# Will this change to a Trainium2 kernel pass its check?

The kernel runs 4 model parts in a row (aimv2, gmlpb, mamba370, rnnt) on the 8 cores of one Trainium2 chip. It is written with Tile and Bass and kept as a source tree under src/, which a build step joins into one file. The check builds it, runs it in the instruction-level simulator with the race detector on, and compares the outputs with a reference. The source before the change passes.

## The change

~~~diff
--- a/src/rnnt/last.py
+++ b/src/rnnt/last.py
@@ -5,7 +5,7 @@
 from src.rnnt.drive import drive
 from src.rnnt.loads import biases
 from src.rnnt.loop import loop
-from src.rnnt.mlp import mlp
+from src.rnnt.mlp import mlp, residual, statistics
 def last(k):
     nc = k.nc
     with section(k, "last"):
@@ -25,10 +25,16 @@
         k.pool.hold(nc.vector, padded)
         k.stream.issue("rup0")
         k.stream.issue("rdn0")
+        half = []
         rest = Feed(own.w_out(k, 1, gained, lambda: None, k.bank[1]))
-        end = loop(k, ready, rest)
-        rest.drain()
-        k.stream.issue("rdn1")
+        def between(i):
+            if rest.take(2) < 2:
+                k.stream.issue("rdn1")
+            if i == 6:
+                half.append(residual(k, 0, k.dve.n))
+            if i == 7:
+                statistics(k, 0, half[0])
+        end = loop(k, ready, between)
         nc.scalar.preload_act_table_set(LN_EXP)
         end = mlp(k, end)
         finished(k, "y3", (k.dve, end))
--- a/src/rnnt/loop.py
+++ b/src/rnnt/loop.py
@@ -1,24 +1,25 @@
 from src.common.dims import A, ACT, ALU, BF16, SEQ, STEPS
-BANKS = ((4, 5), (2, 3))
+R, N, Z, TURN = 4, 5, 2, 6
+BACK = ((R, 1), (N, 0), (Z, 2))
+DRIVE = ((R, 0, 0), (N, 1, 128), (Z, 2, 0))
+def mm(k, out, lhsT, rhs, start, stop=False):
+    return k.nc.tensor.matmul(out, lhsT, rhs, start=start, stop=stop, skip_group_check=True)
 def turn(k, slot, src, ready):
     nc, pe, dve = k.nc, k.pe, k.dve
     dve.hold(nc.tensor, ready)
-    pt = k.bank[6][:].bitcast(BF16)
+    pt = k.bank[TURN][:].bitcast(BF16)
     pe.hold(nc.vector, pe(nc.tensor.transpose(pt[:, 0:128], src, k["ident"][:])))
     c = dve(nc.vector.tensor_copy(k["trT"][:, slot, :], pt[:, 0:128]))
     if slot:
         view = pt[:, 0:128].rearrange("p (g b) -> p g b", g=4)[:, :, 0:SEQ]
         dve(nc.vector.tensor_copy(k["trC"][:, :, SEQ * (slot - 1):SEQ * slot], view))
     return c
-def drive_part(k, i):
-    a, z = (k.bank[b] for b in BANKS[i % 2])
-    for g in range(4):
-        mm(k, a[32 * g:32 * g + 32, 128:384], k["sel"][0:A, i, :], k["drive"][:, 0:2, 128 * g:128 * g + 128], True)
-    for g in range(4):
-        mm(k, z[32 * g:32 * g + 32, 0:128], k["sel"][0:A, i, :], k["drive"][:, 2, 128 * g:128 * g + 128], True)
-def mm(k, out, lhsT, rhs, start, stop=False):
-    return k.nc.tensor.matmul(out, lhsT, rhs, start=start, stop=stop, skip_group_check=True)
-def loop(k, ready, feed):
+def drive_part(k, i, free):
+    for (bank, gate, lo), (lane, c) in zip(DRIVE, free):
+        lane.hold(k.nc.tensor, c)
+        for g in range(4):
+            mm(k, k.bank[bank][32 * g:32 * g + 32, lo:lo + 128], k["sel"][0:A, i, :], k["drive"][:, gate, 128 * g:128 * g + 128], True)
+def loop(k, ready, between):
     nc, pe, act, dve = k.nc, k.pe, k.act, k.dve
     state = [k["state0"], k["state1"]]
     hb, rg, zg, ng, rn, rn2, zh, omz, nt = (k[n] for n in ("hb", "rg", "zg", "ng", "rn", "rn2", "zh", "omz", "nt"))
@@ -27,26 +28,30 @@
     for lane, c in ready:
         lane.hold(nc.tensor, c)
     k.stream.ready(nc.tensor, "rback0", "rback1")
-    drive_part(k, 0)
+    drive_part(k, 0, [(dve, 0)] * 3)
     for i in range(STEPS):
-        a, z = (k.bank[b] for b in BANKS[i % 2])
         old, new = state[i % 2], state[1 - i % 2]
         dve.hold(nc.tensor, flipped)
-        for bank, cols, gates in ((a, slice(0, 256), slice(0, 2)), (z, slice(0, 128), 2)):
+        done = {}
+        for bank, gate in BACK:
             for kt in range(4):
                 for g in range(4):
-                    w = k[f"rback{kt // 2}"][:, kt % 2, gates, 128 * g:128 * g + 128]
-                    last = mm(k, bank[32 * g:32 * g + 32, cols], k["trT"][:, i, 32 * kt:32 * kt + 32], w, False, kt == 3)
-            pe.hold(nc.scalar, pe(last))
-            act(nc.scalar.activation((rg if bank is a else zg)[:], bank[:, 128:256] if bank is a else bank[:, 0:128], ACT.Sigmoid))
+                    w = k[f"rback{kt // 2}"][:, kt % 2, gate, 128 * g:128 * g + 128]
+                    last = mm(k, k.bank[bank][32 * g:32 * g + 32, 0:128], k["trT"][:, i, 32 * kt:32 * kt + 32], w, False, kt == 3)
+            done[bank] = pe(last)
+        pe.hold(nc.scalar, done[R])
+        r_read = act(nc.scalar.activation(rg[:], k.bank[R][:, 0:128], ACT.Sigmoid))
+        pe.hold(nc.scalar, done[Z])
+        z_read = act(nc.scalar.activation(zg[:], k.bank[Z][:, 0:128], ACT.Sigmoid))
+        act.hold(nc.vector, r_read)
+        pe.hold(nc.vector, done[N])
+        dve(nc.vector.tensor_tensor(rn[:], rg[:], k.bank[N][:, 0:128], ALU.mult))
+        dve.hold(nc.vector)
+        n_read = dve(nc.vector.tensor_tensor(rn2[:], rn[:], k.bank[N][:, 128:256], ALU.add))
         if i + 1 < STEPS:
-            drive_part(k, i + 1)
-        feed.take(2)
-        act.hold(nc.vector, act.n - 1)
-        dve(nc.vector.tensor_tensor(rn[:], rg[:], a[:, 0:128], ALU.mult))
-        dve.hold(nc.vector)
-        dve.hold(nc.scalar, dve(nc.vector.tensor_tensor(rn2[:], rn[:], a[:, 256:384], ALU.add)))
-        act.hold(nc.vector, act.n)
+            drive_part(k, i + 1, [(act, r_read), (dve, n_read), (act, z_read)])
+        dve.hold(nc.scalar, n_read)
+        act.hold(nc.vector, z_read)
         act(nc.scalar.activation(ng[:], rn2[:], ACT.Tanh))
         dve(nc.vector.tensor_tensor(zh[:], zg[:], old[:], ALU.mult))
         dve(nc.vector.tensor_scalar(omz[:], zg[:], -1.0, 1.0, ALU.mult, ALU.add))
@@ -56,6 +61,7 @@
         dve.hold(nc.vector)
         c = dve(nc.vector.tensor_tensor(hb[:], nt[:], zh[:], ALU.add))
         dve(nc.vector.tensor_tensor(new[:], nt[:], zh[:], ALU.add))
+        between(i)
         flipped = turn(k, i + 1, hb[:], c)
     for h in range(2):
         k.stream.release(f"rback{h}", pe, pe.n)
--- a/src/rnnt/mlp.py
+++ b/src/rnnt/mlp.py
@@ -3,12 +3,13 @@
 from src.common.vectors import column
 from src.rnnt.loop import mm
 HALF = 30
+BANK = (7, 0)
 def residual(k, h, ready):
     k.dve.hold(k.nc.tensor, ready)
     k.stream.ready(k.nc.tensor, "rwo")
     for kt in range(-1, 4):
         for j in range(4):
-            out, cols = k.bank[2 * h][32 * j:32 * j + 32, 0:128], slice(128 * j, 128 * j + 128)
+            out, cols = k.bank[BANK[h]][32 * j:32 * j + 32, 0:128], slice(128 * j, 128 * j + 128)
             if kt < 0:
                 last = mm(k, out, k["ident"][0:64, HALF * h:HALF * h + 32], k["y2"][:, cols], True)
             else:
@@ -17,7 +18,7 @@
 def statistics(k, h, count):
     nc, dve, x3, st = k.nc, k.dve, k["x3"], k["rstats"]
     k.pe.hold(nc.vector, count)
-    dve(nc.vector.tensor_tensor(x3[:, h, :], k.bank[2 * h][:, 0:128], k["bo"][:], ALU.add))
+    dve(nc.vector.tensor_tensor(x3[:, h, :], k.bank[BANK[h]][:, 0:128], k["bo"][:], ALU.add))
     dve.hold(nc.vector)
     dve(nc.vector.bn_stats(st[:, 8 + 6 * h:14 + 6 * h], x3[:, h, :]))
     dve.hold(nc.vector)
@@ -92,7 +93,6 @@
     dve.hold(nc.vector)
     return dve(nc.vector.tensor_tensor(k["y3"][:], bank[:, 0:256].rearrange("p (h f) -> p h f", h=2), k["x3"][:], ALU.add))
 def mlp(k, ready):
-    for h in range(2):
-        statistics(k, h, residual(k, h, ready))
+    statistics(k, 1, residual(k, 1, ready))
     return down(k, up(k, norm(k)))
 
~~~

## Review

The diff moves the bank use of loop.py to banks 4, 5, 2 and 6 and puts residual and statistics of half 0 inside the loop through between. The first hunk is in src/rnnt/last.py. Which tiles, feeds, stream issues and waits does the whole of last.py set up around the loop?

~~~text
$ cat -n src/rnnt/last.py | sed -n '1,60p'
1	from src.common.dims import LN_EXP, SIGMOID
2	from src.common.feed import Feed
3	from src.common.section import behind, finished, section
4	from src.mamba370 import own
5	from src.rnnt.drive import drive
6	from src.rnnt.loads import biases
7	from src.rnnt.loop import loop
8	from src.rnnt.mlp import mlp
9	def last(k):
10	    nc = k.nc
11	    with section(k, "last"):
12	        rows = biases(k, k.io[2])
13	        padded = k.pool(nc.gpsimd.memset(k["trC"][:], 0.0))
14	        nc.scalar.preload_act_table_set(LN_EXP)
15	        gained, squared = own.gains_out(k)
16	        first = Feed(own.w_out(k, 0, gained, lambda: k.act.hold(nc.vector, scale), k.bank[0]))
17	        first.take(4)
18	        scale = own.sums(k, squared, k.bank[1])
19	        nc.scalar.preload_act_table_set(SIGMOID)
20	        first.drain()
21	        ready = k.dve.n
22	        k.io[2].hold(nc.tensor, rows)
23	        ready = drive(k, ready)
24	        k.io[2].hold(nc.vector, rows)
25	        k.pool.hold(nc.vector, padded)
26	        k.stream.issue("rup0")
27	        k.stream.issue("rdn0")
28	        rest = Feed(own.w_out(k, 1, gained, lambda: None, k.bank[1]))
29	        end = loop(k, ready, rest)
30	        rest.drain()
31	        k.stream.issue("rdn1")
32	        nc.scalar.preload_act_table_set(LN_EXP)
33	        end = mlp(k, end)
34	        finished(k, "y3", (k.dve, end))
35	        behind(k)
~~~

last.py showed rest is a Feed over own.w_out with bank 1, drained after loop before rdn1 and mlp; the change drops the drain and issues rdn1 whenever take(2) is below 2. Lines 16 and 28 of last.py lead to own.w_out. How many steps does it yield, and which engines, banks and tiles does each touch?

~~~text
$ cat -n src/mamba370/own.py | sed -n '1,60p'
1	from src.common.dims import AB, ACT, ALU
2	from src.common.flips import flip, flip_out
3	from src.common.norms import rstd
4	from src.common.section import finished
5	from src.common.vectors import column
6	from src.mamba370.config import INNER
7	def norm_in(k, ready, bank):
8	    nc, dve, act, y, st = k.nc, k.dve, k.act, k["y1"], k["mstats"]
9	    dve.hold(nc.vector, ready)
10	    c = dve(nc.vector.scalar_tensor_tensor(k["mjunk"][:], y[0:AB, :], 1 / 512, y[0:AB, :], ALU.mult, ALU.mult, accum_out=st[0:AB, 0:1]))
11	    act.hold(nc.vector, rstd(k, st[0:AB, 1:2], st[0:AB, 0:1], [(dve, c)]))
12	    c = dve(nc.vector.tensor_scalar(k["hn"][:], y[0:AB, :], st[0:AB, 1:2], None, ALU.mult))
13	    dve.hold(nc.tensor, c)
14	    view, c = flip(k, bank, k["hn"][:], AB, 4)
15	    return flip_out(k, k["send4"][:], view, c)
16	def gains_out(k):
17	    nc, m, g = k.nc, k["recv5"][:].rearrange("p c f l -> p (c f) l"), column(k, "mamba370_g_o", 16)
18	    gained = [k.dve(nc.vector.tensor_tensor(k["mg"][:, q:q + 8], m[:, q:q + 8], g[:, q:q + 8].unsqueeze(2).to_broadcast([128, 8, AB]), ALU.mult)) for q in (0, 8)]
19	    return gained, k.act(nc.scalar.activation(k["sq"][:], m, ACT.Square))
20	def sums(k, squared, bank):
21	    nc, pe, st = k.nc, k.pe, k["mstats"]
22	    k.act.hold(nc.tensor, squared)
23	    for q in range(16):
24	        last = nc.tensor.matmul(bank[0:AB, 0:1], k["sq"][:, q, :], k["ones"][:, 0:1], start=q == 0, stop=q == 15)
25	    c = pe(last)
26	    pe.hold(nc.vector, c)
27	    c = k.dve(nc.vector.tensor_scalar(st[0:AB, 4:5], bank[0:AB, 0:1], 1 / INNER, None, ALU.mult))
28	    return rstd(k, st[0:AB, 5:6], st[0:AB, 4:5], [(k.dve, c)])
29	def w_out(k, n, gained, scale, bank):
30	    nc, pe = k.nc, k.pe
31	    for q in range(16):
32	        if q % 8 == 0:
33	            k.dve.hold(nc.tensor, gained[q // 8])
34	            k.stream.ready(nc.tensor, f"mwo{n}{q // 8}")
35	        last = nc.tensor.matmul(bank[0:AB, :], k["mg"][:, q, :], k[f"mwo{n}{q // 8}"][:, q % 8, :], start=q == 0, stop=q == 15)
36	        if q == 15:
37	            c = pe(last)
38	            for h in range(2):
39	                k.stream.release(f"mwo{n}{h}", pe, c)
40	            pe.hold(nc.vector, c)
41	            scale()
42	            c = k.dve(nc.vector.scalar_tensor_tensor(k["y2"][:, 512 * n:512 * n + 512], bank[0:AB, :], k["mstats"][0:AB, 5:6], k["y1"][0:AB, :], ALU.mult, ALU.add))
43	            finished(k, "y2", (k.dve, c))
44	        if q % 2:
45	            yield
~~~

The diff makes between test the return value of rest.take(2), from the class Feed that last.py imports at line 2. What does take return, how does drain differ, and what do dims.py's STEPS and SEQ and the section helpers under src/common say?

~~~text
$ grep -rnE 'def |return|next\(|STEPS|SEQ|yield|class |for |if |taken|count' src/common
src/common/section.py:3:def section(k, name):
src/common/section.py:4:    for lane in k.lanes:
src/common/section.py:9:        yield
src/common/section.py:10:        ends = [(lane, lane.n) for lane in k.lanes if lane.n and lane not in k.loose]
src/common/section.py:11:        for tensor_name, tensor in k.used.items():
src/common/section.py:12:            for lane, count in k.early.get(tensor_name, ends):
src/common/section.py:13:                done.setdefault((lane.sem, count), []).append(tensor[:])
src/common/section.py:14:        for lane in k.lanes:
src/common/section.py:15:            if lane.n:
src/common/section.py:18:def finished(k, names, *at):
src/common/section.py:19:    for n in [names] if isinstance(names, str) else names:
src/common/section.py:21:def behind(k):
src/common/section.py:25:    if k.pool.n:
src/common/kit.py:4:class Banks:
src/common/kit.py:5:    def __init__(self, k):
src/common/kit.py:7:    def __getitem__(self, b):
src/common/kit.py:8:        if isinstance(b, slice):
src/common/kit.py:9:            return [self[i] for i in range(8)[b]]
src/common/kit.py:10:        if self.k.used is not None:
src/common/kit.py:12:        return self.k.arena.bank[b]
src/common/kit.py:13:class Kit:
src/common/kit.py:14:    def __init__(self, tc, ins, outs, plans):
src/common/kit.py:16:        self.ins, self.outs = {n: t[:] for n, t in ins.items()}, [o[:] for o in outs]
src/common/kit.py:19:        self.plan = {n: p for plan in plans for n, p in plan.items()}
src/common/kit.py:22:        self.pe, self.act, self.dve, self.pool = self.engine_lanes = [Lane(tc, n) for n in ("pe", "act", "dve", "pool")]
src/common/kit.py:23:        self.io = [Lane(tc, f"io{i}") for i in range(16)]
src/common/kit.py:26:    def place(self, name, offset, shape, dtype=BF16):
src/common/kit.py:28:        if self.used is not None:
src/common/kit.py:30:        return t
src/common/kit.py:31:    def __getitem__(self, name):
src/common/kit.py:32:        if name not in self.kept:
src/common/kit.py:33:            return self.place(name, *self.plan[name])
src/common/kit.py:34:        if self.used is not None:
src/common/kit.py:36:        return self.kept[name]
src/common/outputs.py:2:from src.common.dims import A, AB, ABC, BF16, CORES, D, SEQ
src/common/outputs.py:3:def on_first(k):
src/common/outputs.py:4:    return k.tc.If(k.core == 0)
src/common/outputs.py:5:def gather(k, *sources):
src/common/outputs.py:6:    out = [k.nc.dram_tensor(name, [CORES, *t.shape], BF16) for name, t in sources]
src/common/outputs.py:7:    exchange.send(k, *[(g[:], t, "R p f -> S R p f") for g, (_, t) in zip(out, sources)])
(161 lines in all)
~~~

own.w_out yields at odd q, eight times for 16 q, reads mg and the mwo tiles, and writes y2 from its bank, bank[1] for rest; the grep did not reach Feed or dims.py. Open from the diff: residual of half 0 running early. Which tiles, columns, banks and waits does mlp.py use?

~~~text
$ cat -n src/rnnt/mlp.py | sed -n '1,80p'
1	from src.common.dims import ACT, ALU, BF16
2	from src.common.norms import rstd
3	from src.common.vectors import column
4	from src.rnnt.loop import mm
5	HALF = 30
6	def residual(k, h, ready):
7	    k.dve.hold(k.nc.tensor, ready)
8	    k.stream.ready(k.nc.tensor, "rwo")
9	    for kt in range(-1, 4):
10	        for j in range(4):
11	            out, cols = k.bank[2 * h][32 * j:32 * j + 32, 0:128], slice(128 * j, 128 * j + 128)
12	            if kt < 0:
13	                last = mm(k, out, k["ident"][0:64, HALF * h:HALF * h + 32], k["y2"][:, cols], True)
14	            else:
15	                last = mm(k, out, k["trC"][:, kt, HALF * h:HALF * h + 32], k["rwo"][:, kt, cols], False, kt == 3)
16	    return k.pe(last)
17	def statistics(k, h, count):
18	    nc, dve, x3, st = k.nc, k.dve, k["x3"], k["rstats"]
19	    k.pe.hold(nc.vector, count)
20	    dve(nc.vector.tensor_tensor(x3[:, h, :], k.bank[2 * h][:, 0:128], k["bo"][:], ALU.add))
21	    dve.hold(nc.vector)
22	    dve(nc.vector.bn_stats(st[:, 8 + 6 * h:14 + 6 * h], x3[:, h, :]))
23	    dve.hold(nc.vector)
24	    return dve(nc.vector.bn_aggr(st[:, 2 * h:2 * h + 2], st[:, 8 + 6 * h:14 + 6 * h]))
25	def norm(k):
26	    nc, pe, act, dve, st = k.nc, k.pe, k.act, k.dve, k["rstats"]
27	    rows = st[:, 0:4].rearrange("p (h s) -> p s h", s=2)
28	    mean, spread = st[:, 4:6], st[:, 6:8]
29	    dve.hold(nc.tensor)
30	    c = pe(nc.tensor.matmul(k.bank[1][:, 0:2], k["fold4"][:], rows[:, 0], start=True, stop=True))
31	    pe.hold(nc.vector, c)
32	    dve(nc.vector.tensor_copy(mean, k.bank[1][:, 0:2]))
33	    dve.hold(nc.vector)
34	    dve(nc.vector.tensor_tensor(spread, rows[:, 0], mean, ALU.subtract))
35	    dve.hold(nc.vector)
36	    dve(nc.vector.tensor_tensor(spread, spread, spread, ALU.mult))
37	    dve.hold(nc.vector)
38	    dve.hold(nc.tensor, dve(nc.vector.tensor_tensor(spread, spread, rows[:, 1], ALU.add)))
39	    c = pe(nc.tensor.matmul(k.bank[1][:, 0:2], k["fold4"][:], spread, start=True, stop=True))
40	    act.hold(nc.vector, rstd(k, st[:, 20:22], k.bank[1][:, 0:2], [(pe, c)]))
41	    for h in range(2):
42	        last = nc.vector.tensor_scalar(k["rhn"][:, h, :], k["x3"][:, h, :], st[:, 4 + h:5 + h], st[:, 20 + h:21 + h], ALU.subtract, ALU.mult)
43	    dve.hold(nc.tensor, dve(last))
44	    ps = k.bank[7][:].bitcast(BF16)
45	    for h in range(2):
46	        last = nc.tensor.transpose(ps[:, 128 * h:128 * h + 128], k["rhn"][:, h, :], k["ident"][:])
47	    pe.hold(nc.vector, pe(last))
48	    g, b = column(k, "rnnt_g_m", 4), column(k, "rnnt_b_m", 4)
49	    view = ps[:, 0:256].rearrange("p (h j t) -> p j h t", h=2, j=4)
50	    for j in range(4):
51	        last = nc.vector.tensor_scalar(k["rhT"][:, j], view[:, j], g[:, j:j + 1], b[:, j:j + 1], ALU.mult, ALU.add)
52	    return dve(last)
53	def up(k, ready):
54	    nc, pe, act, dve, bias = k.nc, k.pe, k.act, k.dve, column(k, "rnnt_b_mup", 16)
55	    dve.hold(nc.tensor, ready)
56	    k.stream.ready(nc.tensor, "rup0", "rup1", "rdn0", "rdn1")
57	    done = []
58	    for g in range(4):
59	        bank = k.bank[2 + g]
60	        for i in range(4):
61	            f = 4 * g + i
62	            for kt in range(4):
63	                last = nc.tensor.matmul(bank[:, 64 * i:64 * i + 64], k[f"rup{f // 8}"][:, kt, 128 * (f % 8):128 * (f % 8) + 128], k["rhT"][:, kt], start=kt == 0, stop=kt == 3)
64	        c = pe(last)
65	        out = k["rhid"][:, 4 * g:4 * g + 4, :]
66	        if g % 2:
67	            pe.hold(nc.vector, c)
68	            dve.hold(nc.vector)
69	            dve(nc.vector.tensor_tensor(k["rtmp"][:], bank[:, 0:256].rearrange("p (i t) -> p i t", i=4), bias[:, 4 * g:4 * g + 4].unsqueeze(2).to_broadcast([128, 4, 64]), ALU.add))
70	            dve.hold(nc.vector)
71	            done.append((dve, dve(nc.vector.tensor_scalar(out, k["rtmp"][:], 0.0, None, ALU.max))))
72	        else:
73	            pe.hold(nc.scalar, c)
74	            for i in range(4):
75	                last = nc.scalar.activation(out[:, i], bank[:, 64 * i:64 * i + 64], ACT.Relu, bias=bias[:, 4 * g + i:4 * g + i + 1])
76	            done.append((act, act(last)))
77	    return done
78	def down(k, done):
79	    nc, pe, dve, bank = k.nc, k.pe, k.dve, k.bank[6]
80	    dve(nc.vector.tensor_tensor(k["x3"][:], k["x3"][:], k["bmd"][:].unsqueeze(1).to_broadcast([128, 2, 128]), ALU.add))
~~~

The file src/common/feed.py is named by the import at last.py line 2, and the earlier grep was cut before it. What do take and drain return, and how often can rdn1 be issued by repeated short takes?

~~~text
$ grep -rnE . src/common/feed.py
1:class Feed:
2:    def __init__(self, *pieces):
3:        self.queue = list(pieces)
4:    def add(self, *pieces):
5:        self.queue += pieces
6:    def take(self, n=1):
7:        for i in range(n):
8:            while self.queue:
9:                try:
10:                    next(self.queue[0])
11:                    break
12:                except StopIteration:
13:                    self.queue.pop(0)
14:            else:
15:                return i
16:        return n
17:    def drain(self):
18:        while self.take():
19:            pass
20:def warm(k, bank, n, columns=512):
21:    for _ in range(n):
22:        last = k.nc.tensor.matmul(bank[:, 0:columns], k["ones"][:], k["ones"][:, 0:1].to_broadcast([128, columns]), start=True, stop=True)
23:    return k.pe(last)
~~~

The diff names rwo, rdn1, rback, x3, rstats, trC, bo and y2, and own.py showed mg and mwo. Where in src are these streams and tiles planned, placed, issued and released, and what is STEPS?

~~~text
$ grep -rnE '"(rwo|rdn[01]|rup[01]|rback[01]|x3|rstats|trC|bo|y2|mg|state[01]|drive|rg)"|rwo|rdn|^STEPS|STEPS =|def issue|def ready|def release' src
src/schedule.py:44:    y2, = outputs.gather(k, ("y2_all", k["y2"][:]))
src/common/dims.py:6:STEPS, SEQ = 10, 6
src/common/stream.py:25:    def issue(self, upto):
src/common/stream.py:34:    def ready(self, engine, *names):
src/common/stream.py:38:    def release(self, name, lane, count, last=True):
src/mamba370/plan.py:35:    "mg": (W + 24576, [128, 16, AB], BF16),
src/mamba370/plan.py:37:    "y2": (W + 22528, [AB, DIM], BF16),
src/mamba370/own.py:18:    gained = [k.dve(nc.vector.tensor_tensor(k["mg"][:, q:q + 8], m[:, q:q + 8], g[:, q:q + 8].unsqueeze(2).to_broadcast([128, 8, AB]), ALU.mult)) for q in (0, 8)]
src/mamba370/own.py:35:        last = nc.tensor.matmul(bank[0:AB, :], k["mg"][:, q, :], k[f"mwo{n}{q // 8}"][:, q % 8, :], start=q == 0, stop=q == 15)
src/mamba370/own.py:42:            c = k.dve(nc.vector.scalar_tensor_tensor(k["y2"][:, 512 * n:512 * n + 512], bank[0:AB, :], k["mstats"][0:AB, 5:6], k["y1"][0:AB, :], ALU.mult, ALU.add))
src/mamba370/own.py:43:            finished(k, "y2", (k.dve, c))
src/rnnt/drive.py:5:    xT, out = k["rxT"], k["drive"]
src/rnnt/drive.py:7:    view, c = flip(k, k.bank[7], k["y2"][0:A, 0:512], A, 4)
src/rnnt/last.py:13:        padded = k.pool(nc.gpsimd.memset(k["trC"][:], 0.0))
src/rnnt/last.py:26:        k.stream.issue("rup0")
src/rnnt/last.py:27:        k.stream.issue("rdn0")
src/rnnt/last.py:31:        k.stream.issue("rdn1")
src/rnnt/loop.py:11:        dve(nc.vector.tensor_copy(k["trC"][:, :, SEQ * (slot - 1):SEQ * slot], view))
src/rnnt/loop.py:16:        mm(k, a[32 * g:32 * g + 32, 128:384], k["sel"][0:A, i, :], k["drive"][:, 0:2, 128 * g:128 * g + 128], True)
src/rnnt/loop.py:18:        mm(k, z[32 * g:32 * g + 32, 0:128], k["sel"][0:A, i, :], k["drive"][:, 2, 128 * g:128 * g + 128], True)
src/rnnt/loop.py:23:    state = [k["state0"], k["state1"]]
src/rnnt/loop.py:24:    hb, rg, zg, ng, rn, rn2, zh, omz, nt = (k[n] for n in ("hb", "rg", "zg", "ng", "rn", "rn2", "zh", "omz", "nt"))
src/rnnt/loop.py:29:    k.stream.ready(nc.tensor, "rback0", "rback1")
src/rnnt/mlp.py:8:    k.stream.ready(k.nc.tensor, "rwo")
src/rnnt/mlp.py:13:                last = mm(k, out, k["ident"][0:64, HALF * h:HALF * h + 32], k["y2"][:, cols], True)
src/rnnt/mlp.py:15:                last = mm(k, out, k["trC"][:, kt, HALF * h:HALF * h + 32], k["rwo"][:, kt, cols], False, kt == 3)
src/rnnt/mlp.py:18:    nc, dve, x3, st = k.nc, k.dve, k["x3"], k["rstats"]
src/rnnt/mlp.py:20:    dve(nc.vector.tensor_tensor(x3[:, h, :], k.bank[2 * h][:, 0:128], k["bo"][:], ALU.add))
src/rnnt/mlp.py:26:    nc, pe, act, dve, st = k.nc, k.pe, k.act, k.dve, k["rstats"]
src/rnnt/mlp.py:42:        last = nc.vector.tensor_scalar(k["rhn"][:, h, :], k["x3"][:, h, :], st[:, 4 + h:5 + h], st[:, 20 + h:21 + h], ALU.subtract, ALU.mult)
src/rnnt/mlp.py:56:    k.stream.ready(nc.tensor, "rup0", "rup1", "rdn0", "rdn1")
src/rnnt/mlp.py:80:    dve(nc.vector.tensor_tensor(k["x3"][:], k["x3"][:], k["bmd"][:].unsqueeze(1).to_broadcast([128, 2, 128]), ALU.add))
src/rnnt/mlp.py:86:                last = mm(k, bank[32 * j:32 * j + 32, 128 * h:128 * h + 128], k["rhid"][:, f, 32 * h:32 * h + 32], k[f"rdn{f // 8}"][:, f % 8, 128 * j:128 * j + 128],
src/rnnt/mlp.py:89:    for name in ("rwo", "rup0", "rup1", "rdn0", "rdn1"):
src/rnnt/mlp.py:93:    return dve(nc.vector.tensor_tensor(k["y3"][:], bank[:, 0:256].rearrange("p (h f) -> p h f", h=2), k["x3"][:], ALU.add))
src/rnnt/plan.py:7:    "drive": (W + 42272, [A, 3, DIM], BF16),
src/rnnt/plan.py:9:    "state0": (W + 48160, [128, 128], F32),
src/rnnt/plan.py:10:    "state1": (W + 48672, [128, 128], F32),
src/rnnt/plan.py:12:    **{n: (W + 49440 + 512 * i, [128, 128], F32) for i, n in enumerate(("rg", "zg", "ng", "rn", "rn2", "zh", "omz", "nt"))},
src/rnnt/plan.py:13:    "trC": (W + 53536, [128, 4, 64], BF16),
(46 lines in all)
~~~

feed.py shows take returns 0 once spent, so with STEPS 10 and eight yields rdn1 can be issued for i from 4 to 9, six times. mlp.py shows bank 7 and rdn1 later. From the grep, stream.py lines 25 to 38: is a repeated issue harmless, and what do issue, ready and release wait on?

~~~text
$ cat -n src/common/stream.py | sed -n '1,60p'
1	from src.common.arena import RING, SLOT, SLOTS
2	from src.common.lanes import Lane
3	from src.common.section import finished
4	class Stream:
5	    def __init__(self, k, loads, slots):
6	        self.k, self.loads, self.next = k, loads, 0
7	        self.lane = [Lane(k.tc, f"slot{s}") for s in range(SLOTS)]
8	        self.slot = {load[0]: s for load, s in zip(loads, slots, strict=True)}
9	        self.holder, self.freed = {}, set()
10	        self.credit, self.arrival = {}, {}
11	        k.lanes += self.lane
12	        k.loose |= set(self.lane)
13	    def restart(self):
14	        self.credit, self.arrival = {}, {}
15	    def take(self, engine):
16	        name, shape, _ = self.loads[self.next]
17	        s = self.slot[name]
18	        old = self.holder.get(s)
19	        assert old is None or old in self.freed, f"{name} would overwrite {old}, which is still in use"
20	        for lane, count in self.credit.pop(s, ()):
21	            lane.hold(engine, count)
22	        self.holder[s] = name
23	        self.next += 1
24	        return self.k.place(name, RING + SLOT * s, shape)
25	    def issue(self, upto):
26	        k = self.k
27	        while upto not in self.holder.values() or self.holder[self.slot[upto]] != upto:
28	            name, _, parts = self.loads[self.next]
29	            t, lane = self.take(k.nc.sync), self.lane[self.slot[name]]
30	            for where, src in parts(k):
31	                lane.dma(k.nc.sync.dma_start(out=t[where], in_=src))
32	            self.arrival[name] = lane.n
33	            finished(k, name, (lane, lane.n))
34	    def ready(self, engine, *names):
35	        for name in names:
36	            if name in self.arrival:
37	                self.lane[self.slot[name]].hold(engine, self.arrival[name])
38	    def release(self, name, lane, count, last=True):
39	        s = self.slot[name]
40	        arrived = [(self.lane[s], self.arrival[name])] if name in self.arrival else []
41	        finished(self.k, name, *arrived, (lane, count))
42	        if last:
43	            self.credit[s] = ((lane, count),)
44	            self.freed.add(name)
~~~

The same grep placed trC, state0, drive and rg in src/rnnt/plan.py, and no plan line for rdn1 or x3 was among the 40 lines printed of 46. At which offsets do x3, rstats, bo and the loop tiles lie?

~~~text
$ cat -n src/rnnt/plan.py | sed -n '1,50p'
1	from src.common.arena import WORK as W
2	from src.common.dims import A, BF16, F32, STEPS
3	from src.rnnt.config import DIM, GATES
4	PLAN = {
5	    "rrow": (W + 16896, [1, GATES], BF16),
6	    "rxT": (W + 41760, [128, 4, A], BF16),
7	    "drive": (W + 42272, [A, 3, DIM], BF16),
8	    "trT": (W + 45344, [128, STEPS + 1, 128], BF16),
9	    "state0": (W + 48160, [128, 128], F32),
10	    "state1": (W + 48672, [128, 128], F32),
11	    "hb": (W + 49184, [128, 128], BF16),
12	    **{n: (W + 49440 + 512 * i, [128, 128], F32) for i, n in enumerate(("rg", "zg", "ng", "rn", "rn2", "zh", "omz", "nt"))},
13	    "trC": (W + 53536, [128, 4, 64], BF16),
14	    "bo": (W + 19968, [128, 128], BF16),
15	    "bmd": (W + 20224, [128, 128], BF16),
16	    "x3": (W + 54048, [128, 2, 128], F32),
17	    "rhn": (W + 55072, [128, 2, 128], BF16),
18	    "rhT": (W + 55584, [128, 4, 64], BF16),
19	    "rtmp": (W + 56096, [128, 4, 64], F32),
20	    "rhid": (W + 57120, [128, 16, 64], BF16),
21	    "y3": (W + 59168, [128, 2, 128], BF16),
22	    "rstats": (W + 59680, [128, 24], F32),
23	}
~~~

The grep showed drive.py line 7 flipping y2 through bank 7, which residual of half 0 now writes, and loop.py reads the tile drive. Which reads of bank 7 and of the other banks does drive.py leave outstanding, and what does it return as ready?

~~~text
$ cat -n src/rnnt/drive.py | sed -n '1,30p'
1	from src.common.dims import A
2	from src.common.flips import flip, flip_out
3	def drive(k, ready):
4	    nc, pe, act, dve = k.nc, k.pe, k.act, k.dve
5	    xT, out = k["rxT"], k["drive"]
6	    dve.hold(nc.tensor, ready)
7	    view, c = flip(k, k.bank[7], k["y2"][0:A, 0:512], A, 4)
8	    dve.hold(nc.tensor, flip_out(k, xT[:], view, c))
9	    for i, gate in enumerate((0, 2, 1)):
10	        ps = k.bank[2 + i]
11	        k.stream.ready(nc.tensor, "rin0", "rin1")
12	        for kt in range(4):
13	            nc.tensor.matmul(ps[0:A, :], xT[:, kt, :], k[f"rin{kt // 2}"][:, kt % 2, gate, :], start=kt == 0, stop=False)
14	        c = pe(nc.tensor.matmul(ps[0:A, :], k["ones"][0:1, 0:A], k["rrow"][:, 512 * gate:512 * gate + 512], start=False, stop=True))
15	        if i == 1:
16	            pe.hold(nc.vector, c)
17	            dve(nc.vector.tensor_copy(out[:, i, :], ps[0:A, :]))
18	        else:
19	            pe.hold(nc.scalar, c)
20	            act(nc.scalar.copy(out[:, i, :], ps[0:A, :]))
21	    for h in range(2):
22	        k.stream.release(f"rin{h}", pe, c)
23	    return [(dve, dve.n), (act, act.n)]
~~~

stream.issue takes a name called upto, and the grep showed schedule.py line 44 gathering y2. In which order does schedule.py list the streamed weights, and who runs before and after the section last?

~~~text
$ cat -n src/schedule.py | sed -n '1,60p'
1	from src.aimv2 import loads as aimv2_loads
2	from src.aimv2.attention import attention
3	from src.aimv2.dense import dense
4	from src.common import exchange, outputs, vectors
5	from src.common.dims import AB, ABC
6	from src.common.section import section
7	from src.gmlpb import loads as gmlpb_loads
8	from src.gmlpb.dense_out import dense_out
9	from src.gmlpb.spatial import spatial
10	from src.mamba370 import loads as mamba_loads
11	from src.mamba370.sequence import sequence
12	from src.rnnt.last import last
13	from src.rnnt import loads as rnnt_loads
14	LOADS = [*gmlpb_loads.POSITION, *aimv2_loads.FIRST, *mamba_loads.W_IN, *aimv2_loads.DOWN[0], *gmlpb_loads.W_IN, *gmlpb_loads.W_OUT,
15	         *aimv2_loads.DOWN[1], *mamba_loads.W_OUT[0], *rnnt_loads.GATES, *mamba_loads.W_OUT[1], *rnnt_loads.DENSE]
16	SLOT = [*range(14), 1,
17	        0, 2, 3,
18	        4, 5, 6,
19	        7, 8, 9, 10, 11,
20	        12, 13, 1,
21	        0, 2,
22	        7, 8, 9, 10,
23	        11, 3,
24	        7, 8, 0, 2, 11]
25	def run(k):
26	    outs = k.outs
27	    attention(k)
28	    turn = "R e S t -> S e R t"
29	    exchange.send(k, (k["recv1a"][:], k["send1a"][:], turn), (k["recv1b"][:], k["send1b"][:], turn))
30	    with section(k, "vectors"):
31	        vectors.turn(k, k.bank[4:6])
32	    dense(k)
33	    exchange.send(k, (k["recv2"][:], k["gvn"][:].rearrange("p (s f) -> p s f", s=8), "R t S f -> S t R f"))
34	    spatial(k)
35	    exchange.send(k, (k["recv3"][:], k["send3"][:], "R f S q t -> S f R q t"))
36	    dense_out(k)
37	    exchange.send(k, (k["recv4"][:], k["send4"][:], "R p q l -> S p R q l"))
38	    y1, = outputs.gather(k, ("y1_all", k["y1"][:]))
39	    sequence(k)
40	    exchange.send(k, (k["recv5"][:], k["send5"][:], "R p S f l -> S p R f l"))
41	    first, rest = outputs.gather(k, ("y0_first", k["y0_0"][:]), ("y0_rest", k["y0_1"][:]))
42	    last(k)
43	    outputs.store(k, outs[1], y1, ABC)
44	    y2, = outputs.gather(k, ("y2_all", k["y2"][:]))
45	    outputs.store(k, outs[0], first, ABC)
46	    outputs.store_last(k, outs[0], rest)
47	    outputs.store(k, outs[2], y2, AB)
48	    outputs.store_halves(k, outs[3], outputs.gather_halves(k, k["y3"]))
~~~

stream.py shows issue stops when rdn1 already holds its slot, so repeats are harmless; plan.py puts x3 at W + 54048, after trC; drive.py ends with dve and act counts. From plan.py: who else is placed from W + 50000 up, and what do the unseen loop.py tail lines return?

~~~text
$ grep -rnE 'W \+ 5[0-9]{4}|act\.hold\(nc\.vector, act\.n|return (flipped|dve\.n)|nt\[:\], |return c$' src
src/aimv2/plan.py:22:    "mixn": (W + 50176, [128, 4, 128], BF16),
src/aimv2/plan.py:41:    "xo_0": (W + 59136, [ABC, DIM], BF16),
src/aimv2/attend.py:68:        return c
src/aimv2/gate_up.py:42:    return dve.n
src/common/consts.py:25:    return c
src/gmlpb/plan.py:13:    "gxn": (W + 50976, [ABC, DIM], BF16),
src/gmlpb/plan.py:14:    "ghT": (W + 52000, [128, 4, ABC], BF16),
src/gmlpb/plan.py:15:    "gstats": (W + 52768, [ABC, 32], F32),
src/gmlpb/plan.py:16:    "gv": (W + 52896, [ABC, HALF], F32),
src/gmlpb/plan.py:17:    "send3": (W + 52896, [ABC, CORES, 2, ABC], BF16),
src/gmlpb/plan.py:18:    "prod": (W + 55968, [ABC, 16, ABC], BF16),
src/gmlpb/plan.py:19:    "gvn": (W + 59040, [ABC, HALF], BF16),
src/mamba370/plan.py:19:    "th1": (W + 50944, [128, T], BF16),
src/mamba370/plan.py:20:    "runc": (W + 51968, [128, 4, 4], F32),
src/mamba370/plan.py:21:    "dtc": (W + 52032, [128, 4, 4], F32),
src/mamba370/plan.py:22:    "vd": (W + 52096, [128, 4, 4, 64], BF16),
src/mamba370/plan.py:23:    "gtd": (W + 54144, [128, 4, 128], BF16),
src/mamba370/plan.py:24:    "gto": (W + 55168, [128, 768], BF16),
src/mamba370/plan.py:25:    "fdd0": (W + 56704, [128, 4, 128], BF16),
src/mamba370/plan.py:26:    "fdo0": (W + 57728, [128, 768], BF16),
src/mamba370/plan.py:29:    "dg": (W + 59264, [128, 4, 128], F32),
src/mamba370/steps.py:17:    return c
src/rnnt/loop.py:12:    return c
src/rnnt/loop.py:45:        act.hold(nc.vector, act.n - 1)
src/rnnt/loop.py:49:        act.hold(nc.vector, act.n)
src/rnnt/loop.py:55:        dve(nc.vector.tensor_tensor(nt[:], ng[:], omz[:], ALU.mult))
src/rnnt/loop.py:57:        c = dve(nc.vector.tensor_tensor(hb[:], nt[:], zh[:], ALU.add))
src/rnnt/loop.py:58:        dve(nc.vector.tensor_tensor(new[:], nt[:], zh[:], ALU.add))
src/rnnt/loop.py:62:    return dve.n
src/rnnt/plan.py:13:    "trC": (W + 53536, [128, 4, 64], BF16),
src/rnnt/plan.py:16:    "x3": (W + 54048, [128, 2, 128], F32),
src/rnnt/plan.py:17:    "rhn": (W + 55072, [128, 2, 128], BF16),
src/rnnt/plan.py:18:    "rhT": (W + 55584, [128, 4, 64], BF16),
src/rnnt/plan.py:19:    "rtmp": (W + 56096, [128, 4, 64], F32),
src/rnnt/plan.py:20:    "rhid": (W + 57120, [128, 16, 64], BF16),
src/rnnt/plan.py:21:    "y3": (W + 59168, [128, 2, 128], BF16),
src/rnnt/plan.py:22:    "rstats": (W + 59680, [128, 24], F32),
~~~

stream.py line 2 imports Lane from src/common/lanes.py, and the diff calls drive_part with count 0 on dve and adds holds on r_read, n_read and z_read. What does hold do with a count of 0, with no count, and with counts already waited for?

~~~text
$ cat -n src/common/lanes.py | sed -n '1,60p'
1	class Lane:
2	    def __init__(self, tc, name):
3	        self.sem, self.n, self.seen = tc.alloc_semaphore(name), 0, {}
4	    def restart(self):
5	        self.n, self.seen = 0, {}
6	    def __call__(self, inst, by=1):
7	        inst.then_inc(self.sem, by)
8	        self.n += by
9	        return self.n
10	    def dma(self, inst):
11	        return self(inst, 16)
12	    def hold(self, engine, count=None):
13	        count = self.n if count is None else count
14	        if count > self.seen.get(engine.engine, 0):
15	            engine.wait_ge(self.sem, count)
16	            self.seen[engine.engine] = count
17	class Ring:
18	    def __init__(self, items):
19	        self.items, self.turn = list(items), -1
20	        self.credit = [None] * len(self.items)
21	    def restart(self):
22	        self.credit = [None] * len(self.items)
23	    def take(self, *engines):
24	        self.turn += 1
25	        credit = self.credit[self.turn % len(self.items)]
26	        for lane, count in credit or ():
27	            for engine in engines:
28	                lane.hold(engine, count)
29	        return self.items[self.turn % len(self.items)]
30	    def give(self, *credit, back=0):
31	        self.credit[(self.turn - back) % len(self.items)] = credit
~~~

The grep showed x3 and rstats over mamba370's gtd and dg, loop returning dve.n, and act.hold lines 45 and 49; lines 53 and 54 of loop.py stayed unread. lanes.py shows hold skips count 0 and counts already seen. The remaining question for the run: do these reused banks and early statements pass?

## Verdict

1. The change gives the gates fixed banks 4, 5, 2, moves residual and statistics of half 0 into steps 6 and 7 using bank 7, and issues rdn1 after a short take.
2. Bank reuse: alternating banks separated steps before. Now drive_part waits on r_read, n_read, z_read, the scalar and vector reads of those banks; rn precedes rn2 on vector. Count 0 emits no wait (lanes.py 14), and drive.py line 23's counts are held first.
3. Bank 7: drive.py lines 7-8 make tensor wait for flip_out. norm's transposes follow dve holds after statistics. Bank 0: half 1 waits for loop's dve.n.
4. trC: with SEQ 6, slots 1 to 6 fill columns 0 to 35 before step 6's between; residual reads 0 to 31 and holds dve.n. Slot 7 starts at 36.
5. rdn1: own.py yields eight times, so step 4 is the first short take; mwo10 and mwo11 are already released (own.py 38-39). stream.py line 27 makes repeats harmless. The names holding the slots in DENSE were not read; slot 11 for rdn1 is likely.
6. x3 (W+54048) begins where trC ends; loop tiles end at trC's start. It overlaps vd and gtd of mamba370; their release was not read, so this stays open, likely covered by section ends.
7. N's columns 0:128 take their start=False matmuls after drive's start=True matmuls on the same bank, as before. The weightiest risk is bank reuse, and it is covered.

Forecast: passes.

## The check

~~~text
tile_stack_aimv2_gmlpb_mamba370_rnnt.py: 51 modules, 1910 lines
Relative error of output 0 in the simulator: 3.386e-03
Relative error of output 1 in the simulator: 5.303e-03
Relative error of output 2 in the simulator: 7.127e-03
Relative error of output 3 in the simulator: 8.396e-03
1 passed
~~~

## What the pass rests on

The changed kernel passed with output errors up to 8.396e-03, so the reused banks and early statistics are sound in the simulator. One wait it may rest on is drive_part's wait for n_read before bank 5 is started again. From that: how do the library sources describe RaceCondition?

~~~text
$ grep -rnE 'RaceCondition|race_detect|pending.zero|pending_zero' lib/concourse
(library or docs, not printed)
~~~

The removed wait would sit in the changed src/rnnt/loop.py, whose step body was seen in the diff with lines 53 to 55 of the old file missing. Does any other hold on the tensor engine between rn2 and drive_part order bank 5 there?

~~~text
$ cat -n src/rnnt/loop.py | sed -n '14,70p'
14	        view = pt[:, 0:128].rearrange("p (g b) -> p g b", g=4)[:, :, 0:SEQ]
15	        dve(nc.vector.tensor_copy(k["trC"][:, :, SEQ * (slot - 1):SEQ * slot], view))
16	    return c
17	def drive_part(k, i, free):
18	    for (bank, gate, lo), (lane, c) in zip(DRIVE, free):
19	        lane.hold(k.nc.tensor, c)
20	        for g in range(4):
21	            mm(k, k.bank[bank][32 * g:32 * g + 32, lo:lo + 128], k["sel"][0:A, i, :], k["drive"][:, gate, 128 * g:128 * g + 128], True)
22	def loop(k, ready, between):
23	    nc, pe, act, dve = k.nc, k.pe, k.act, k.dve
24	    state = [k["state0"], k["state1"]]
25	    hb, rg, zg, ng, rn, rn2, zh, omz, nt = (k[n] for n in ("hb", "rg", "zg", "ng", "rn", "rn2", "zh", "omz", "nt"))
26	    first = dve(nc.vector.tensor_copy(state[0][:], k["h0"][:]))
27	    flipped = turn(k, 0, k["h0"][:], first)
28	    for lane, c in ready:
29	        lane.hold(nc.tensor, c)
30	    k.stream.ready(nc.tensor, "rback0", "rback1")
31	    drive_part(k, 0, [(dve, 0)] * 3)
32	    for i in range(STEPS):
33	        old, new = state[i % 2], state[1 - i % 2]
34	        dve.hold(nc.tensor, flipped)
35	        done = {}
36	        for bank, gate in BACK:
37	            for kt in range(4):
38	                for g in range(4):
39	                    w = k[f"rback{kt // 2}"][:, kt % 2, gate, 128 * g:128 * g + 128]
40	                    last = mm(k, k.bank[bank][32 * g:32 * g + 32, 0:128], k["trT"][:, i, 32 * kt:32 * kt + 32], w, False, kt == 3)
41	            done[bank] = pe(last)
42	        pe.hold(nc.scalar, done[R])
43	        r_read = act(nc.scalar.activation(rg[:], k.bank[R][:, 0:128], ACT.Sigmoid))
44	        pe.hold(nc.scalar, done[Z])
45	        z_read = act(nc.scalar.activation(zg[:], k.bank[Z][:, 0:128], ACT.Sigmoid))
46	        act.hold(nc.vector, r_read)
47	        pe.hold(nc.vector, done[N])
48	        dve(nc.vector.tensor_tensor(rn[:], rg[:], k.bank[N][:, 0:128], ALU.mult))
49	        dve.hold(nc.vector)
50	        n_read = dve(nc.vector.tensor_tensor(rn2[:], rn[:], k.bank[N][:, 128:256], ALU.add))
51	        if i + 1 < STEPS:
52	            drive_part(k, i + 1, [(act, r_read), (dve, n_read), (act, z_read)])
53	        dve.hold(nc.scalar, n_read)
54	        act.hold(nc.vector, z_read)
55	        act(nc.scalar.activation(ng[:], rn2[:], ACT.Tanh))
56	        dve(nc.vector.tensor_tensor(zh[:], zg[:], old[:], ALU.mult))
57	        dve(nc.vector.tensor_scalar(omz[:], zg[:], -1.0, 1.0, ALU.mult, ALU.add))
58	        act.hold(nc.vector)
59	        dve.hold(nc.vector)
60	        dve(nc.vector.tensor_tensor(nt[:], ng[:], omz[:], ALU.mult))
61	        dve.hold(nc.vector)
62	        c = dve(nc.vector.tensor_tensor(hb[:], nt[:], zh[:], ALU.add))
63	        dve(nc.vector.tensor_tensor(new[:], nt[:], zh[:], ALU.add))
64	        between(i)
65	        flipped = turn(k, i + 1, hb[:], c)
66	    for h in range(2):
67	        k.stream.release(f"rback{h}", pe, pe.n)
68	    return dve.n
~~~

The step body shows that after r_read, drive_part's lane hold for n_read at lines 17 to 19 is the one wait between the rn and rn2 reads of bank 5 and its new start. The grep pointed to race_detector.pyi line 44, PsumBankConflict. What does that class report, as against RaceCondition?

~~~text
$ cat -n lib/concourse/race_detector.pyi | sed -n '36,90p'
(library or docs, not printed)
~~~

race_detector.pyi lines 44 to 49 describe PsumBankConflict as a kind of RaceCondition, one case of which is two engines touching the same bank of PSUM in the same quadrant of 32 partitions with no order between them; reads count too, and the bytes need not overlap. The n_read wait prevents just that on bank 5. Does replacing n_read by 0 in the drive_part call produce such a report?

The hold of n_read on the tensor engine guards bank 5. Vector reads columns 0 to 127 for rn and 128 to 255 for rn2, while drive_part for the next step starts columns 128 to 255 afresh. The former bank alternation is gone. With count 0, Lane.hold emits no wait; of this step's bank reads, r_read orders the tensor engine behind the scalar read of bank 4 alone, and the next wait, z_read, comes after the N matmuls. Tensor writes and vector reads of bank 5 are then unordered, so the race detector should report the pair.

~~~diff
--- a/src/rnnt/loop.py
+++ b/src/rnnt/loop.py
@@ -49,7 +49,7 @@
         dve.hold(nc.vector)
         n_read = dve(nc.vector.tensor_tensor(rn2[:], rn[:], k.bank[N][:, 128:256], ALU.add))
         if i + 1 < STEPS:
-            drive_part(k, i + 1, [(act, r_read), (dve, n_read), (act, z_read)])
+            drive_part(k, i + 1, [(act, r_read), (dve, 0), (act, z_read)])
         dve.hold(nc.scalar, n_read)
         act.hold(nc.vector, z_read)
         act(nc.scalar.activation(ng[:], rn2[:], ACT.Tanh))
~~~

Data race: the race detector likely stops the run with PsumBankConflict, or its parent RaceCondition, between a tensor matmul of drive_part (loop.py line 21) and a vector read of bank 5 at line 48 or 50.

~~~text
tile_stack_aimv2_gmlpb_mamba370_rnnt.py: 51 modules, 1910 lines
E   concourse.bass_interp.WorkerRaceCondition: Worker process crashed during simulation: 1 (exit code 1), 2 (exit code 1), 3 (exit code 1), 4 (exit code 1), 5 (exit code 1), 6 (exit code 1), 7 (exit code 1), 8 (exit code 1)
E   Worker 1 raised bass_rust.PsumBankConflict: PSUM bank conflict (core 0): PE WRITE(bank5) and the earlier DVE READ(bank5) both use PSUM bank 5, partitions 0-31, and nothing orders them: the earlier instruction is DVE instruction #241 and engine PE is only synchronized with DVE instructions through #240. Two engines may not access one 2048-byte PSUM bank within the same 32-partition quadrant at the same time, reads included and whether or not their bytes overlap (here partitions 0-127 on DVE and 0-31 on PE): the bank is one single-ported RAM per partition and the hardware does not arbitrate. On trn2 the NEFF runs to completion and NRT reports TRAINIUM_NC_ERROR_TYPE_PSUM_COLLISION (NRT_EXEC_COMPLETED_WITH_ERR, code 1004), a colliding read can return corrupted data and a colliding Activation or DVE write is mostly dropped; measured for every pairing of a PE write, an Activation read or write and a DVE read or write in one block, clean across quadrants and across banks. Order the two with a semaphore wait, or put them on different banks. (neuron-cc's scheduler fences such pairs, in a 
E   Prior Instruction I-2918 : DVE TensorTensor wait:S[pe]>=185 out=[dt.float32@timed_kernel/rn_2839_set:[[128, 128], [1, 128]]] in=[dt.float32@timed_kernel/rg_2836_set:[[128, 128], [1, 128]], dt.float32@bank5_set:[[512, 128], [1, 128]]] op=AluOpType.mult  update:S[dve]++1 layer=timed_kernel
E   Current Instruction I-2926 :  PE Matmult out=[dt.float32@bank5_set+128:[[512, 32], [1, 128]]] in=[dt.bfloat16@timed_kernel/drive_2792_set+512:[[1536, 60], [1, 128]], dt.bfloat16@timed_kernel/sel_565_set+32:[[320, 60], [1, 32]]] start_tensor_calc=True stop_tensor_calc=False tile_size=(64, 32) tile_position=(0, 0)  layer=timed_kernel
E   Prior READ AP: PhysicalAccessPattern(ap=[[512, 128], [1, 128]], offset=0, dtype=dt.float32, dynamic_ap_info=None, memref='bank5', memsetref='bank5_set', shape_register=None, bass_ap=None)
E   Current WRITE AP: PhysicalAccessPattern(ap=[[512, 32], [1, 128]], offset=128, dtype=dt.float32, dynamic_ap_info=None, memref='bank5', memsetref='bank5_set', shape_register=None, bass_ap=None)
E   Prior Instruction Traceback:
E     File "test_sim_stack_aimv2_gmlpb_mamba370_rnnt.py", line 1161, in test_tile_stack_aimv2_gmlpb_mamba370_rnnt
E       _rtest()
E     File "test_sim_stack_aimv2_gmlpb_mamba370_rnnt.py", line 867, in test_tile_stack_aimv2_gmlpb_mamba370_rnnt
E       _ret = tile_stack_aimv2_gmlpb_mamba370_rnnt_kernel(tc, ins, outs)
E     File "src/main.py:26, in tile_stack_aimv2_gmlpb_mamba370_rnnt_kernel
E       schedule__run(k)
E     File "src/schedule.py:42, in schedule__run
E       rnnt_last__last(k)
E     File "src/rnnt/last.py:37, in rnnt_last__last
E       end = rnnt_loop__loop(k, ready, between)
E     File "src/rnnt/loop.py:48, in rnnt_loop__loop
E       dve(nc.vector.tensor_tensor(rn[:], rg[:], k.bank[rnnt_loop__N][:, 0:128], common_dims__ALU.mult))
E   Current Instruction Traceback:
E     File "test_sim_stack_aimv2_gmlpb_mamba370_rnnt.py", line 1161, in test_tile_stack_aimv2_gmlpb_mamba370_rnnt
E       _rtest()
E     File "test_sim_stack_aimv2_gmlpb_mamba370_rnnt.py", line 867, in test_tile_stack_aimv2_gmlpb_mamba370_rnnt
E       _ret = tile_stack_aimv2_gmlpb_mamba370_rnnt_kernel(tc, ins, outs)
E     File "src/main.py:26, in tile_stack_aimv2_gmlpb_mamba370_rnnt_kernel
E       schedule__run(k)
E     File "src/schedule.py:42, in schedule__run
E       rnnt_last__last(k)
E     File "src/rnnt/last.py:37, in rnnt_last__last
E       end = rnnt_loop__loop(k, ready, between)
E     File "src/rnnt/loop.py:52, in rnnt_loop__loop
E       rnnt_loop__drive_part(k, i + 1, [(act, r_read), (dve, 0), (act, z_read)])
E     File "src/rnnt/loop.py:21, in rnnt_loop__drive_part
E       rnnt_loop__mm(k, k.bank[bank][32 * g:32 * g + 32, lo:lo + 128], k["sel"][0:common_dims__A, i, :], k["drive"][:, gate, 128 * g:128 * g + 128], True)
E     File "src/rnnt/loop.py:6, in rnnt_loop__mm
E       return k.nc.tensor.matmul(out, lhsT, rhs, start=start, stop=stop, skip_group_check=True)
E   (The other workers' errors are in this exception's `raised`, and on stderr.)
1 failed
~~~

## Why

In the changed src/rnnt/loop.py each gate keeps one PSUM bank, so drive_part for the next step writes banks that the current step reads. Before its matmuls on banks 4, 5 and 2 the tensor engine waits for r_read, n_read and z_read in turn. The changed kernel passed. With n_read replaced by 0 in that call, worker 1 reported PsumBankConflict on bank 5: the matmul at line 21 against the vector read for rn at line 48, with PE synchronized only through DVE instruction 240 while that read was 241. The runs isolate the n_read wait alone; r_read, z_read, bank 7 and the repeated rdn1 issue were not tested separately.

Here, starting the next step's drive held on alternating banks and on the same banks behind waits for their readers, and failed on bank 5 once its wait was gone.

Read before the verdict: src/rnnt/last.py:1-60, src/mamba370/own.py:1-60, src/rnnt/mlp.py:1-80, src/common/stream.py:1-60, src/rnnt/plan.py:1-50, src/rnnt/drive.py:1-30, src/schedule.py:1-60, src/common/lanes.py:1-60.
